# Will this change to a Trainium2 kernel pass its check?

The kernel runs 3 model parts in a row (dino, conformer, roberta) on the 8 cores of one Trainium2 chip. It is written with Tile and Bass and kept as a source tree under src/, which a build step joins into one file. The check builds it, runs it in the instruction-level simulator with the race detector on, and compares the outputs with a reference. The source before the change passes.

## The change

~~~diff
--- a/src/roberta/layers.py
+++ b/src/roberta/layers.py
@@ -6,11 +6,11 @@
 from src.roberta.plan import PAIRS
 from src.roberta.start import start
 from src.roberta.steps import (
-    A, ACT, add, B, down, down_both, exp_table, f_add, f_read, f_residual, f_root, f_scale, f_turn, own_z, POOL, read,
+    A, ACT, add, B, down, down_both, exp_table, f_add, f_read, f_residual, f_root, f_scale, f_turn, first_residual, own_z, POOL, read,
     residual, root, scale, send_down, Steps, turn, w,
 )
 def begin_B(layer):
-    return (own_z(B, 1), own_z(B, 0)) if layer == 0 else (own_z(B, 1),)
+    return (first_residual(B), own_z(B, 1), own_z(B, 0)) if layer == 0 else (own_z(B, 1),)
 def _ffn(k, steps, layer):
     ffn, scratch = steps.ffn, k.consts.scratch
     if layer == 0:
--- a/src/roberta/orders.py
+++ b/src/roberta/orders.py
@@ -11,12 +11,11 @@
     S(A, 1), top(A, 1), S(A, 0), own("w_v", 2), own("w_v", 3), own_out("w_v", on=ACT), peer("w_v", 0),
     peer("w_v", 1), turn_top(A, 1), top(A, 0), turn_top(A, 0), copy_top(A, 0), S(B, 0), top(B, 0), ST(A, 0),
     exps(A, 0), copy_top(A, 1, on=ACT), peer("w_v", 2), peer("w_v", 3), peer_out("w_v", on=ACT), ST(A, 1),
-    exps(A, 1), S(B, 1), PV(A, 0), first_residual(A), first_residual(B),
-    mix(A, 0), turn_top(B, 0), copy_top(B, 0), PV(A, 1), turn_mix(A, 0), copy_mix(A, 0, on=ACT),
+    exps(A, 1), S(B, 1), PV(A, 0), mix(A, 0), turn_top(B, 0), copy_top(B, 0), PV(A, 1), turn_mix(A, 0), copy_mix(A, 0, on=ACT),
     ST(B, 0), exps(B, 0), mix(A, 1), turn_mix(A, 1), copy_mix(A, 1), O(A, 0, 0), O(A, 0, 1),
     send_O(A, 0, on=ACT), O(A, 2, 0), O(A, 2, 1), send_O(A, 2, on=ACT), top(B, 1), turn_top(B, 1),
-    O(A, 3, 0), copy_top(B, 1), own_z(A, 0), own_z(A, 2), ST(B, 1), exps(B, 1), PV(B, 0), O(A, 3, 1), mix(B, 0), send_O(A, 3, on=ACT),
-    own_z(A, 3), turn_mix(B, 0), copy_mix(B, 0, on=ACT), PV(B, 1), mix(B, 1), add(A, 0), w(28), norm_columns, turn_mix(B, 1),
+    O(A, 3, 0), copy_top(B, 1), first_residual(A), own_z(A, 0), own_z(A, 2), ST(B, 1), exps(B, 1), PV(B, 0),
+    O(A, 3, 1), mix(B, 0), send_O(A, 3, on=ACT), own_z(A, 3), turn_mix(B, 0), copy_mix(B, 0, on=ACT), PV(B, 1), mix(B, 1), add(A, 0), w(28), norm_columns, turn_mix(B, 1),
     copy_mix(B, 1, on=ACT), O(B, 1, 0), O(B, 1, 1), send_O(B, 1, on=ACT), add(A, 2), add(A, 3), root(A, on=ACT),
     O(B, 0, 0), O(B, 0, 1), send_O(B, 0, on=ACT), gelu_table, scale(A, 0), warm(2), turn(A, 0), scale(A, 1), turn(A, 1),
     read(A, 4, on=ACT), turn(A, 2), read(A, 0), read(A, 6), read(A, 1), read(A, 7), read(A, 2), read(A, 3),
@@ -38,9 +37,8 @@
         Q_out(B, 1, on=ACT), PV(A, 1), mix(A, 1), turn_mix(A, 0), copy_mix(A, 0, on=ACT), ST(B, 0), exps(B, 0),
         S(B, 1), turn_mix(A, 1), copy_mix(A, 1), O(A, 0, 0), O(A, 0, 1), send_O(A, 0, on=ACT),
         O(A, 2, 0), O(A, 2, 1), send_O(A, 2, on=ACT), top(B, 1), turn_top(B, 1), O(A, 3, 0),
-        copy_top(B, 1), own_z(A, 0), own_z(A, 2), ST(B, 1), exps(B, 1), PV(B, 0), O(A, 3, 1), mix(B, 0), send_O(A, 3, on=ACT), own_z(A, 3), add(A, 0),
-        turn_mix(B, 0), copy_mix(B, 0, on=ACT),
-        warm(1), PV(B, 1), mix(B, 1), warm(1), turn_mix(B, 1), copy_mix(B, 1, on=ACT), add(A, 2),
+        copy_top(B, 1), own_z(A, 0), own_z(A, 2), ST(B, 1), exps(B, 1), PV(B, 0), O(A, 3, 1), mix(B, 0),
+        send_O(A, 3, on=ACT), own_z(A, 3), add(A, 0), turn_mix(B, 0), copy_mix(B, 0, on=ACT), warm(1), PV(B, 1), mix(B, 1), warm(1), turn_mix(B, 1), copy_mix(B, 1, on=ACT), add(A, 2),
         add(A, 3), root(A, on=ACT), scale(A, 0), scale(A, 1), O(B, 1, 0), O(B, 1, 1), send_O(B, 1, on=ACT), gelu_table,
         O(B, 0, 0), O(B, 0, 1), turn(A, 0), turn(A, 1), turn(A, 2), read(A, 0), send_OR(B, 0), w(behind_B), read(A, 1),
         read(A, 6), read(A, 2), read(A, 7), read(A, 4, on=ACT), read(A, 5, on=ACT), read(A, 3), up1(A),
~~~

## Review

The diff moves first_residual(A) later in the list of layer 0 and takes first_residual(B) into begin_B of src/roberta/layers.py. Where are first_residual, begin_B and own_z defined and used in src?

~~~text
$ grep -rnE 'first_residual|begin_B|own_z|f_residual' src
src/roberta/layers.py:9:    A, ACT, add, B, down, down_both, exp_table, f_add, f_read, f_residual, f_root, f_scale, f_turn, own_z, POOL, read,
src/roberta/layers.py:12:def begin_B(layer):
src/roberta/layers.py:13:    return (own_z(B, 1), own_z(B, 0)) if layer == 0 else (own_z(B, 1),)
src/roberta/layers.py:23:    steps(residual(A), *begin_B(layer), add(B, 0), add(B, 1), root(B, on=on), scale(B, 0), scale(B, 1))
src/roberta/layers.py:33:    steps(f_add(A, 0), f_add(A, 1), f_root(A, on=POOL), f_scale(A, 0), f_scale(A, 1), f_residual(A, on=POOL))
src/roberta/layers.py:44:    steps(residual(A), *begin_B(NL - 1), add(B, 0), add(B, 1), root(B, on=POOL), scale(B, 0), scale(B, 1))
src/roberta/start.py:79:def first_residual(k, X):
src/roberta/steps.py:6:from src.roberta.start import first_residual as make_first_residual
src/roberta/steps.py:33:first_residual = step(lambda s, X, on: make_first_residual(s.k, X))
src/roberta/steps.py:44:own_z, _ = both_norms(lambda norm, ch, on: norm.begin(ch))
src/roberta/steps.py:50:residual, f_residual = both_norms(lambda norm, on: norm.residual(on == POOL))
src/roberta/orders.py:2:    A, ACT, add, B, bias_columns, copy_mix, copy_top, exp_table, exps, f_add, f_read, f_residual, f_root, f_scale,
src/roberta/orders.py:3:    f_turn, first_residual, gelu, gelu_table, K, K_out, mix, norm_columns, O, own, own_out, peer, peer_out, POOL,
src/roberta/orders.py:4:    own_z, PV, Q, Q_out, read, root, S, scale, send_down, send_O, send_OR, ST, top, turn, turn_mix, turn_top, up1, up2,
src/roberta/orders.py:14:    exps(A, 1), S(B, 1), PV(A, 0), first_residual(A), first_residual(B),
src/roberta/orders.py:18:    O(A, 3, 0), copy_top(B, 1), own_z(A, 0), own_z(A, 2), ST(B, 1), exps(B, 1), PV(B, 0), O(A, 3, 1), mix(B, 0), send_O(A, 3, on=ACT),
src/roberta/orders.py:19:    own_z(A, 3), turn_mix(B, 0), copy_mix(B, 0, on=ACT), PV(B, 1), mix(B, 1), add(A, 0), w(28), norm_columns, turn_mix(B, 1),
src/roberta/orders.py:32:        f_residual(B, on=POOL), f_read(B, 5, on=ACT), K_out(A, 1, on=ACT), f_read(B, 0), f_read(B, 1), V(B, 0),
src/roberta/orders.py:41:        copy_top(B, 1), own_z(A, 0), own_z(A, 2), ST(B, 1), exps(B, 1), PV(B, 0), O(A, 3, 1), mix(B, 0), send_O(A, 3, on=ACT), own_z(A, 3), add(A, 0),
~~~

first_residual is defined at src/roberta/start.py:79, begin_B is unpacked after residual(A) at layers.py:23 and 44, and own_z calls norm.begin. Which tiles does start.py set?

~~~text
$ cat -n src/roberta/start.py | sed -n '1,80p'
1	from src.common.base import ALU, BF16, P
2	from src.common.constants import spread_diagonal
3	from src.common.order import follow
4	from src.common.vectors import Columns
5	from src.roberta.config import D, DH, DL, KD, KF, NL, VP
6	from src.roberta.plan import keep_tiles
7	class Params:
8	    def __init__(self, k):
9	        self.k, self.rows = k, {}
10	    def _load(self, engine, ring, names, n, width, *layout):
11	        rows = self.k.ring_tile(ring)[0 : n * len(names), 0:width]
12	        columns = Columns(self.k.area("columns"), names[0], [(name, n) for name in names], *layout, rows=rows)
13	        columns.load(engine, self.k.ins)
14	        return columns
15	    def load_qk(self, engine):
16	        self.qk = self._load(engine, "zn", ("b_q", "b_k", "b_v"), NL, DL, DL // P)
17	    def load_ln(self, engine):
18	        self.ln = self._load(engine, "zn", ("g_a", "b_a", "g_m", "b_m"), NL, D, KD)
19	    def load_up(self, engine):
20	        self.up = self._load(engine, "z", ("b_up",), NL * KF, P)
21	    def make(self, *columns):
22	        k = self.k
23	        for c in columns:
24	            ps = k.bank(c.bank_shape(), BF16)
25	            c.turn(k.pe, ps)
26	            c.store(k.nc, ps)
27	            k.banks.release(ps)
28	    def bias(self, name, layer, c, n=1):
29	        at = self.qk.at[name][0] + layer
30	        return self.qk.cols[:, c, at : at + 1] if n == 1 else self.qk.cols[:, c : c + n, at]
31	    def norm_vectors(self, site, layer, kk):
32	        return [self.ln.col(name, layer, tile=kk) for name in (("g_a", "b_a"), ("g_m", "b_m"))[site]]
33	    def _raw(self, p, a, src, accum_op=ALU.bypass):
34	        flat = self.k.raw[:].rearrange("p a d -> p (a d)")
35	        dst = flat[p : p + 1, D * a : D * (a + src.shape[0])]
36	        self.k.nc.gpsimd.dma_start(out=dst, in_=src.flatten().unsqueeze(0), accum_op=accum_op)
37	    def load_raw_rows(self):
38	        ins = self.k.ins
39	        for p, name in ((0, "b_a"), (32, "b_m"), (64, "g_a"), (96, "g_m")):
40	            self._raw(p, 0, ins[name][:, :])
41	        self._raw(0, 0, ins["b_down"][:, :], ALU.add)
42	        self._raw(32, 0, ins["b_o"][1:NL, :], ALU.add)
43	    def broadcast_rows(self, site, layer, behind=None):
44	        k = self.k
45	        for what, p in (("g", (64, 96)[site]), ("s", (0, 32)[site])):
46	            area = k.area("sums" if (site, layer) == (1, NL - 1) else "rows")
47	            t = area.tile([P, D], BF16, name=f"row_{what}{site}{layer}")
48	            last = k.nc.gpsimd.partition_broadcast(t[:], k.raw[p : p + 1, layer, :])
49	            self.rows.setdefault((site, layer), []).append(t)
50	            if behind is not None:
51	                follow(k.tc, last, behind, "leave the SBUF port to DVE")
52	def prepare(k):
53	    k.raw = k.area("slab_1").place([P, 4, D], BF16, "raw")
54	    params = k.params = Params(k)
55	    params.load_qk(k.nc.scalar)
56	    params._raw(0, 3, k.ins["b_o"][0:1, :])
57	    params.load_ln(k.nc.gpsimd)
58	    params.load_raw_rows()
59	    k.bo_row = k.ring_tile("z")
60	    k.nc.gpsimd.partition_broadcast(k.bo_row[:], k.raw[0:1, 3, :])
61	    params.load_up(k.nc.gpsimd)
62	def start(k, before):
63	    nc = k.nc
64	    keep_tiles(k, before.image)
65	    k.exchange.sent("sent", before.flush())
66	    for t in k.v_tiles:
67	        nc.vector.memset(t[:, :, :, DH:VP], 1.0)
68	    for t in k.negm_tiles:
69	        nc.vector.memset(t[:], 0.0)
70	def selector(k):
71	    k.sel = k.area("small").tile([P, 4, P], BF16, name="sel")
72	    for par in range(2):
73	        spread_diagonal(k.nc, k.sel, k.consts.ident, slice(64 * par, 64 * (par + 1)), 4)
74	def bias_columns(k):
75	    selector(k)
76	    k.params.make(k.params.qk)
77	def norm_columns(k):
78	    k.params.make(k.params.ln, k.params.up)
79	def first_residual(k, X):
80	    res = k.res[0, X] = k.area("hidden").tile([P, D], BF16, name="res", bufs=3)
~~~

start.py:79-80 takes a hidden tile named res with bufs=3 and stores it in k.res; start.py:59-60 puts bo_row in ring z. The body goes on below line 80. What does it read and write, and which engine runs it?

~~~text
$ cat -n src/roberta/start.py | sed -n '79,110p'
79	def first_residual(k, X):
80	    res = k.res[0, X] = k.area("hidden").tile([P, D], BF16, name="res", bufs=3)
81	    k.nc.vector.tensor_tensor(out=res[:], in0=k.x_in[:, X, :], in1=k.bo_row[:], op=ALU.add)
~~~

start.py:53-61 and 80 use ring_tile, bo_row, the area hidden, k.res and k.raw. Where is each of these defined, placed and used in src?

~~~text
$ grep -rnE 'ring_tile|bo_row|"hidden"|\.res\b|\.raw\b|"slab_1"|"z"|"zn"' src
src/roberta/layers.py:75:    out = k.fin[X] = k.area("hidden").tile([P, D], BF16, name="res", bufs=3)
src/roberta/norm.py:19:        self.z = k.ring_tile("z")
src/roberta/norm.py:23:        self.turns = Turn(k, lambda: k.ring_tile("zn"), vectors, lambda kk: dst[:, kk, half(X)])
src/roberta/norm.py:27:        mine, res = self.k.u[self.site, self.X][:, cols], self.k.res[self.site, self.X][:, cols]
src/roberta/norm.py:60:        res = k.area("hidden").tile([P, D], BF16, name="res", bufs=3)
src/roberta/norm.py:63:        k.res[1 - self.site, self.X] = res
src/roberta/config.py:19:        self.u, self.res, self.fin = {}, {}, {}
src/roberta/config.py:30:    def ring_tile(self, name):
src/roberta/start.py:11:        rows = self.k.ring_tile(ring)[0 : n * len(names), 0:width]
src/roberta/start.py:16:        self.qk = self._load(engine, "zn", ("b_q", "b_k", "b_v"), NL, DL, DL // P)
src/roberta/start.py:18:        self.ln = self._load(engine, "zn", ("g_a", "b_a", "g_m", "b_m"), NL, D, KD)
src/roberta/start.py:20:        self.up = self._load(engine, "z", ("b_up",), NL * KF, P)
src/roberta/start.py:34:        flat = self.k.raw[:].rearrange("p a d -> p (a d)")
src/roberta/start.py:48:            last = k.nc.gpsimd.partition_broadcast(t[:], k.raw[p : p + 1, layer, :])
src/roberta/start.py:53:    k.raw = k.area("slab_1").place([P, 4, D], BF16, "raw")
src/roberta/start.py:59:    k.bo_row = k.ring_tile("z")
src/roberta/start.py:60:    k.nc.gpsimd.partition_broadcast(k.bo_row[:], k.raw[0:1, 3, :])
src/roberta/start.py:80:    res = k.res[0, X] = k.area("hidden").tile([P, D], BF16, name="res", bufs=3)
src/roberta/start.py:81:    k.nc.vector.tensor_tensor(out=res[:], in0=k.x_in[:, X, :], in1=k.bo_row[:], op=ALU.add)
src/roberta/attention.py:121:            out=k.u[0, X][:, cols], in0=k.res[0, X][:, cols], scalar=0.5, in1=ps[:], op0=ALU.mult, op1=ALU.add
src/roberta/ffn.py:15:            self.hT = self.k.area("hidden").tile([P, KF, T], BF16, name="hT")
src/roberta/ffn.py:74:            out=u[:, col(ch)], in0=k.res[1, X][:, col(ch)], scalar=0.5, in1=ps[:], op0=ALU.mult, op1=ALU.add
~~~

first_residual runs one nc.vector add of k.x_in and k.bo_row into res (start.py:81). k.res is read at norm.py:27 and attention.py:121, norm.py:19 and 60 take z and res, and norm.py:63 stores res in k.res. Which norm step takes each of these tiles?

~~~text
$ cat -n src/roberta/norm.py | sed -n '1,75p'
1	from src.common.base import ALU, BF16, P
2	from src.common.norm import Stats, column, rstd_by_exp, rstd_by_newton, rstd_by_pow
3	from src.common.turn import Turn
4	from src.roberta.config import D, EPS, KEYS, col, half
5	def send_sums(k, site, X, ch, u, last=False):
6	    key = KEYS[ch]
7	    rows = lambda side: slice(64 * (1 - side), 64 * (2 - side)) if last else slice(0, P)
8	    dst = k.recv[2 * site + X]
9	    copy = (lambda side: dst[rows(side), col(ch)], lambda side: u[rows(side), col(ch)])
10	    k.exchange.to_pair(f"sums{site}{X}{key}", copy, sent=f"sent{X}{key}", sources=[u[:, col(ch)]], aside=last)
11	def receive_sums(k, site, X, ch):
12	    dst = k.recv[2 * site + X]
13	    k.exchange.wait(f"sums{site}{X}{KEYS[ch]}", [dst[:, col(ch)]])
14	    return dst[:, col(ch)]
15	class Norm:
16	    PARTS = (range(0, 4), range(4, 6), range(6, 8))
17	    def __init__(self, k, site, layer, X):
18	        self.k, self.site, self.layer, self.X = k, site, layer, X
19	        self.z = k.ring_tile("z")
20	        self.stats = Stats(k.nc, k.area("small"), 3)
21	        dst = k.x_T if site else k.y_T
22	        vectors = lambda kk: k.params.norm_vectors(site, layer, kk)
23	        self.turns = Turn(k, lambda: k.ring_tile("zn"), vectors, lambda kk: dst[:, kk, half(X)])
24	        self.banks, self.begun = {}, set()
25	    def begin(self, ch):
26	        z, cols = self.z[:, col(ch)], col(ch)
27	        mine, res = self.k.u[self.site, self.X][:, cols], self.k.res[self.site, self.X][:, cols]
28	        self.k.nc.vector.tensor_tensor(out=z, in0=mine, in1=res, op=ALU.add)
29	        self.begun.add(ch)
30	    def add(self, ch):
31	        z = self.z[:, col(ch)]
32	        mine = z if ch in self.begun else self.k.u[self.site, self.X][:, col(ch)]
33	        self.k.nc.vector.tensor_tensor(out=z, in0=mine, in1=receive_sums(self.k, self.site, self.X, ch), op=ALU.add)
34	        self.stats.count(z)
35	    def aggregate(self, on):
36	        k, small = self.k, self.k.area("small")
37	        self.moments()
38	        if on == "GpSimd":
39	            self.rstd = rstd_by_pow(k.nc, small, self.var, EPS, k.consts.minus_half)
40	        elif on == "ACT":
41	            self.rstd = column(small, "rstd")[:]
42	            rstd_by_exp(k.nc, self.rstd, self.var, k.consts.eps[EPS])
43	        else:
44	            self.rstd = rstd_by_newton(k.nc, small, self.var, EPS)
45	    def moments(self):
46	        self.mean, self.var = self.stats.moments(bufs=2)
47	    def normalize(self, ch):
48	        self.normalized = self.turns.normalize(col(ch), self.z[:, col(ch)], (self.mean, self.rstd))
49	    def transpose(self, part):
50	        kks = self.PARTS[part]
51	        self.banks[kks[-1]] = ps = self.k.bank([P, len(kks), P], BF16)
52	        self.turns.turn(kks, ps)
53	    def evacuate(self, kk, on_act):
54	        self.turns.read(kk, on_act)
55	        if kk in self.banks:
56	            self.k.banks.release(self.banks.pop(kk))
57	    def residual(self, on_pool):
58	        k, eng = self.k, self.k.nc.gpsimd if on_pool else self.k.nc.vector
59	        gain, shift = k.params.rows[self.site, self.layer]
60	        res = k.area("hidden").tile([P, D], BF16, name="res", bufs=3)
61	        eng.tensor_tensor(out=res[:], in0=self.turns.xh[:], in1=gain[:], op=ALU.mult)
62	        eng.tensor_tensor(out=res[:], in0=res[:], in1=shift[:], op=ALU.add)
63	        k.res[1 - self.site, self.X] = res
~~~

The grep showed attention.py:121 reading k.res[0, X], norm.py:27 reading k.res at a site, and config.py:30 defining ring_tile. In which function does attention.py:121 run, as O(A, 0, 0) precedes the moved first_residual(A)?

~~~text
$ cat -n src/roberta/attention.py | sed -n '85,140p'
85	        for i in range(4):
86	            pair, par = divmod(i, 2)
87	            probs, values = self.pT[X, g][:, par, pair], self.v[:, :, 4 * g + i, 0 : DH + 1]
88	            k.pe.sum(ps[:, i, 0 : DH + 1], lambda kc: probs[:, kc, :], lambda kc: values[:, kc, :], range(2))
89	    def divide(self, X, g):
90	        k, nc = self.k, self.k.nc
91	        ps = self.ps["pv", X, g]
92	        mix = self.mix[X, g] = k.area("small").tile([P, 256], BF16, name="mix", bufs=2)
93	        rec = k.area("small").tile([P, 4], F32, name="rec", bufs=2)
94	        nc.vector.reciprocal(rec[:], ps[:, :, DH])
95	        divide(nc, mix[:].rearrange("p (h e) -> p h e", h=4), ps[:, :, 0:DH], rec[:])
96	        k.banks.release(ps)
97	    def mix_T(self, X, g):
98	        k = self.k
99	        if X not in self.mixT:
100	            self.mixT[X] = k.area("small").tile([P, KO, P], BF16, name="mixT", bufs=2)
101	        ps = self.ps["xT", X, g] = k.bank([P, 2, P], BF16)
102	        k.pe.transpose_tiles(lambda j: ps[:, j, :], lambda j: self.mix[X, g][:, P * j : P * (j + 1)], range(2))
103	    def mix_T_evac(self, X, g, on_act):
104	        k, ps = self.k, self.ps["xT", X, g]
105	        for j in range(2):
106	            bias = k.params.bias("b_v", self.layer, 2 * g + j)
107	            affine(k.nc, on_act, self.mixT[X][:, 2 * g + j, :], ps[:, j, :], shift=bias)
108	        k.banks.release(ps)
109	    def _o_bank(self, X, ch):
110	        self.ps["o", X, ch] = self.k.bank([P, COLS[ch][1] - COLS[ch][0]])
111	        return self.ps["o", X, ch]
112	    def o_mm(self, X, ch, g):
113	        if X not in self.o:
114	            weight, mix = lambda kk: o(self.k, self.layer, kk), lambda kk: self.mixT[X][:, kk, :]
115	            self.o[X] = ColumnSums(self.k, COLS, lambda ch: self._o_bank(X, ch), mix, weight)
116	        for kk in (2 * g, 2 * g + 1):
117	            self.o[X].mm(ch, kk, kk == KO - 1)
118	    def o_send_residual(self, X, ch):
119	        k, cols, ps = self.k, self.o[X].cols(ch), self.ps["o", X, ch]
120	        k.nc.vector.scalar_tensor_tensor(
121	            out=k.u[0, X][:, cols], in0=k.res[0, X][:, cols], scalar=0.5, in1=ps[:], op0=ALU.mult, op1=ALU.add
122	        )
123	        k.banks.release(ps)
124	        send_sums(k, 0, X, ch, k.u[0, X])
125	    def o_send(self, X, ch, on_act=True):
126	        k = self.k
127	        k.evacuate(k.u[0, X][:, self.o[X].cols(ch)], self.ps["o", X, ch], on_act)
128	        send_sums(k, 0, X, ch, k.u[0, X])
~~~

The grep pointed to config.py:30 for ring_tile, which gives bo_row at start.py:59 and z at norm.py:19. How many buffers does each ring have?

~~~text
$ cat -n src/roberta/config.py | sed -n '1,60p'
1	from src.common.base import BF16, F32, P
2	from src.common.evacuate import copy
3	from src.common.machine import Layer
4	NL = 3
5	T = 256
6	D = 1024
7	H = 8
8	DH = 64
9	DL = H * DH
10	F = 2048
11	KD, KO, KF = D // P, DL // P, F // P
12	VP = 66
13	EPS = 1e-5
14	SCALE = 0.125
15	class Roberta(Layer):
16	    name = "roberta"
17	    def __init__(self, m, ins, out):
18	        super().__init__(m, ins, out)
19	        self.u, self.res, self.fin = {}, {}, {}
20	        self.banks = self.arena.free_banks(4)
21	    def bank(self, shape, dtype=F32, n=1):
22	        return self.banks.take(shape, dtype, n)
23	    def warm(self, n):
24	        ps = self.bank([P, 512])
25	        self.pe.warm(n, ps[:])
26	        self.banks.release(ps)
27	    def evacuate(self, out, ps, on_act, view=None):
28	        copy(self.nc, on_act, out, view(ps) if view else ps[:])
29	        self.banks.release(ps)
30	    def ring_tile(self, name):
31	        return self.area("rings").tile([P, D], BF16, name=name, bufs=2)
32	def half(X):
33	    return slice(P * X, P * (X + 1))
34	COLS = [(0, 512), (512, 1024), (512, 768), (768, 1024), (512, 896), (896, 1024)]
35	KEYS = (0, 1, 1, 3, 1, 3)
36	def col(ch):
37	    return slice(*COLS[ch])
38	def input_shard_spec() -> dict[str, tuple]:
39	    return {
40	        "w_q": (None, None, "hbm"),
41	        "w_k": (None, None, "hbm"),
42	        "w_v": (None, None, "hbm"),
43	        "b_q": (None, "hbm"),
44	        "b_k": (None, "hbm"),
45	        "b_v": (None, "hbm"),
46	        "w_o": (None, "hbm", None),
47	        "w_up": (None, None, "hbm"),
48	        "b_up": (None, "hbm"),
49	        "w_down": (None, "hbm", None),
50	    }
~~~

Ring z has bufs=2 (config.py:31). Its takers are bo_row, up rows and norm.z (start.py:59, 11 and 20, norm.py:19). The hazard: z for A needs a slot of ring z while bo_row still holds one until first_residual(B). Does steps.py create a Norm at the first own_z?

~~~text
$ cat -n src/roberta/steps.py | sed -n '1,75p'
1	from src.common.base import ACTF
2	from src.roberta.attention import Attention
3	from src.roberta.ffn import Ffn
4	from src.roberta.norm import Norm
5	from src.roberta.start import bias_columns as make_bias_columns
6	from src.roberta.start import first_residual as make_first_residual
7	from src.roberta.start import norm_columns as make_norm_columns
8	A, B = 0, 1
9	ACT, POOL = "ACT", "GpSimd"
10	def step(emit):
11	    return lambda *at, on=None: lambda s: emit(s, *at, on)
12	def both_norms(emit):
13	    return [step(lambda s, X, *at, site=site: emit(s.norm_of(site, X), *at)) for site in range(2)]
14	V = step(lambda s, X, i, on: s.att.v_mm(X, (2 * i, 2 * i + 1)))
15	K = step(lambda s, X, c, on: s.att.qk_mm("w_k", X, (c,)))
16	Q = step(lambda s, X, c, on: s.att.qk_mm("w_q", X, (c,)))
17	S = step(lambda s, X, g, on: s.att.scores(X, g))
18	turn_top = step(lambda s, X, g, on: s.att.max_T(X, g))
19	ST = step(lambda s, X, g, on: s.att.probs_mm(X, g))
20	PV = step(lambda s, X, g, on: s.att.values(X, g))
21	turn_mix = step(lambda s, X, g, on: s.att.mix_T(X, g))
22	O = step(lambda s, X, ch, g, on: s.att.o_mm(X, ch, g))
23	up1 = step(lambda s, X, on: s.ffn.up_first(X))
24	up2 = step(lambda s, X, b, on: s.ffn.up_second(X, b))
25	down = step(lambda s, X, ch, i, on: s.ffn.down_mm(X, ch, range(4 * i, 4 * i + 4)))
26	down_both = step(lambda s, X, i, on: s.ffn.down_both(X, range(4 * i, 4 * i + 4)))
27	own = step(lambda s, name, i, on: s.k.hand_over.own.piece(name, i))
28	peer = step(lambda s, name, i, on: s.k.hand_over.peer.piece(name, i))
29	exps = step(lambda s, X, g, on: s.att.probs_exp(X, g))
30	gelu = step(lambda s, X, c, on: s.ffn.gelu_four(X, *divmod(c, 4)))
31	top = step(lambda s, X, g, on: s.att.row_max(X, g))
32	mix = step(lambda s, X, g, on: s.att.divide(X, g))
33	first_residual = step(lambda s, X, on: make_first_residual(s.k, X))
34	send_OR = step(lambda s, X, ch, on: s.att.o_send_residual(X, ch))
35	send_down = step(lambda s, X, ch, on: s.ffn_side().ffn.down_send(X, ch))
36	own_out = step(lambda s, name, on: s.k.hand_over.own.store(s.att, name, on == ACT))
37	peer_out = step(lambda s, name, on: s.k.hand_over.peer.store(s.att, name, on == ACT))
38	V_out = step(lambda s, X, on: s.att.v_evac(X, on == ACT))
39	K_out = step(lambda s, X, g, on: s.att.qk_evac("w_k", X, g, on == ACT))
40	Q_out = step(lambda s, X, g, on: s.att.qk_evac("w_q", X, g, on == ACT))
41	copy_top = step(lambda s, X, g, on: s.att.max_T_evac(X, g, on == ACT))
42	copy_mix = step(lambda s, X, g, on: s.att.mix_T_evac(X, g, on == ACT))
43	send_O = step(lambda s, X, ch, on: s.att.o_send(X, ch, on == ACT))
44	own_z, _ = both_norms(lambda norm, ch, on: norm.begin(ch))
45	add, f_add = both_norms(lambda norm, ch, on: norm.add(ch))
46	root, f_root = both_norms(lambda norm, on: norm.aggregate(on))
47	scale, f_scale = both_norms(lambda norm, ch, on: norm.normalize(ch))
48	turn, f_turn = both_norms(lambda norm, part, on: norm.transpose(part))
49	read, f_read = both_norms(lambda norm, kk, on: norm.evacuate(kk, on == ACT))
50	residual, f_residual = both_norms(lambda norm, on: norm.residual(on == POOL))
51	w = lambda n: lambda s: s.k.stream.burst(n, s.k.pe.last)
52	warm = lambda n: lambda s: s.k.warm(n)
53	exp_table = lambda s: s.k.nc.scalar.preload_act_table_set("natural_log_exp_and_others")
54	gelu_table = lambda s: s.k.table(ACTF.Gelu_apprx_tanh)
55	bias_columns = lambda s: make_bias_columns(s.k)
56	norm_columns = lambda s: make_norm_columns(s.k)
57	class Steps:
58	    def __init__(self, k, layer, prev):
59	        self.k, self.layer, self.prev = k, layer, prev
60	        self.att, self.ffn = Attention(k, layer), Ffn(k, layer)
61	        self.norms = {}
62	    def norm(self, site, X):
63	        if (site, X) not in self.norms:
64	            self.norms[site, X] = Norm(self.k, site, self.layer, X)
65	        return self.norms[site, X]
66	    def norm_of(self, site, X):
67	        return (self.ffn_side() if site else self).norm(site, X)
68	    def ffn_side(self):
69	        return self if self.ffn.started or self.prev is None else self.prev
70	    def __call__(self, *order):
71	        for emit in order:
72	            emit(self)
~~~

norm.py:19 takes z through k.area, and start.py:81 reads k.x_in. Where are area, place, tile and x_in defined?

~~~text
$ grep -rnE 'x_in\b|def area|def tile\b|def tile\(|def place|tile_pool|release|class Area|bufs=bufs' src
src/common/norm.py:5:        self.st = area.tile([P, groups, 6], F32, name=f"stats{groups}", bufs=bufs)
src/common/norm.py:10:        self.mv = self.area.tile([P, 2], F32, name="mv", bufs=bufs)
src/common/norm.py:21:    return area.tile([P, 1], F32, name=name, bufs=bufs)
src/common/arena.py:34:class Area:
src/common/arena.py:39:    def tile(self, shape, dtype, name, tag=None, bufs=1):
src/common/arena.py:53:    def place(self, shape, dtype, name, byte=0, **how):
src/common/arena.py:68:    def release(self, t):
src/common/arena.py:90:    def area(self, name):
src/common/machine.py:33:    def area(self, name):
src/common/softmax.py:15:        self.column = lambda name, i: area.tile([P, 1], F32, name=name, bufs=bufs[i])
src/build.py:181:    def place(name):
src/roberta/norm.py:56:            self.k.banks.release(self.banks.pop(kk))
src/roberta/config.py:26:        self.banks.release(ps)
src/roberta/config.py:29:        self.banks.release(ps)
src/roberta/start.py:27:            k.banks.release(ps)
src/roberta/start.py:81:    k.nc.vector.tensor_tensor(out=res[:], in0=k.x_in[:, X, :], in1=k.bo_row[:], op=ALU.add)
src/roberta/hand_over.py:40:        k.banks.release(ps)
src/roberta/hand_over.py:45:        self.k, k.x_in = k, room.place([P, 2, D], BF16, "x_in")
src/roberta/hand_over.py:50:        return [self.k.x_in, self.peer.turned]
src/roberta/hand_over.py:67:        to_both = lambda r: [(to, self.k.x_in[:, r % 2, :], rows[:], "x_rows") for to in (r ^ 1, r)]
src/roberta/hand_over.py:69:        self.k.exchange.wait("x_rows", [self.k.x_in])
src/roberta/attention.py:42:        k.banks.release(ps)
src/roberta/attention.py:54:        self.k.banks.release(s)
src/roberta/attention.py:81:        k.banks.release(st)
src/roberta/attention.py:96:        k.banks.release(ps)
src/roberta/attention.py:108:        k.banks.release(ps)
src/roberta/attention.py:123:        k.banks.release(ps)
src/roberta/ffn.py:36:            k.banks.release(ps)
src/roberta/ffn.py:46:            k.banks.release(ps)
src/roberta/ffn.py:57:            k.banks.release(t)
src/roberta/ffn.py:76:        k.banks.release(ps)
src/conformer/conv.py:45:def place_halo(c, group, u, on_act):
~~~

start.py:81 would read bo_row after norm.py:19 has taken a third z tile from two buffers. Where does docs describe the release of a rotated tile and a use after it?

~~~text
$ grep -rnE '(released|after release|stale|deadlock|Deadlock|overwritten|use.after|implicit.*release)' docs
(library or docs, not printed)
~~~

steps.py:62-65 creates a Norm at its first use, so z for A is taken at own_z(A, 0), before first_residual(B). x_in is placed at hand_over.py:45. The grep pointed to Area.tile at arena.py:39 and place at 53. How is the slot of a ring tile given out?

~~~text
$ cat -n src/common/arena.py | sed -n '1,80p'
1	from typing import NamedTuple
2	from src.common.base import BYTES, F32
3	SBUF_BYTES = 212832
4	ALIGN = 32
5	BANK_BYTES = 2048
6	N_BANKS = 8
7	class Span(NamedTuple):
8	    at: int
9	    size: int
10	    first: str
11	    last: str
12	class Banks(NamedTuple):
13	    first: int
14	    width: int = 1
15	    places: int = 1
16	def size_of(shape, dtype):
17	    n = BYTES[dtype]
18	    for s in shape[1:]:
19	        n *= s
20	    return -(-n // ALIGN) * ALIGN
21	def check_plan(spans, banks, when):
22	    for stage, plan in banks.items():
23	        taken = [b for first, width, places in plan.values() for b in range(first, first + width * places)]
24	        if len(taken) > len(set(taken)) or max(taken, default=0) >= N_BANKS:
25	            raise ValueError(f"stage {stage} has too many PSUM banks, or uses one twice")
26	    seen = []
27	    for name, (at, size, first, last) in spans.items():
28	        if at % ALIGN or at < 0 or at + size > SBUF_BYTES or when[first] > when[last]:
29	            raise ValueError(f"area {name} is misplaced")
30	        for other, lo, hi, a, b in seen:
31	            if at < hi and lo < at + size and when[first] <= b and a <= when[last]:
32	                raise ValueError(f"areas {name} and {other} share bytes in one stage")
33	        seen.append((name, at, at + size, when[first], when[last]))
34	class Area:
35	    def __init__(self, arena, name):
36	        self.arena, self.name = arena, name
37	        self.at, self.size, self.first, self.last = arena.plan[name]
38	        self.used, self.places = 0, {}
39	    def tile(self, shape, dtype, name, tag=None, bufs=1):
40	        n, tag = size_of(shape, dtype), tag or name
41	        if tag not in self.places:
42	            self.places[tag] = (self.room(n * bufs)[1], n, bufs)
43	        byte, size, bufs = self.places[tag]
44	        if n > size or (bufs > 1 and n < size):
45	            raise ValueError(f"{name} has another size than the first tile {tag}")
46	        return self.place(shape, dtype, name, byte, **({} if bufs == 1 else {"tag": f"{self.name}.{tag}", "bufs": bufs}))
47	    def room(self, size, byte=None):
48	        if byte is None:
49	            byte, self.used = self.used, self.used + size
50	        if byte + size > self.size:
51	            raise ValueError(f"area {self.name} has no room for {size} bytes at {byte}")
52	        return self, byte
53	    def place(self, shape, dtype, name, byte=0, **how):
54	        self.room(size_of(shape, dtype) * how.get("bufs", 1), byte)
55	        self.arena.check_stage(self)
56	        return self.arena.sbuf.tile(shape, dtype, name=name, offset=self.at + byte, **how)
57	class FreeBanks:
58	    def __init__(self, pool, first):
59	        self.pool, self.free, self.held = pool, [(first + i) % N_BANKS for i in range(N_BANKS)], {}
60	    def take(self, shape, dtype=F32, n=1):
61	        starts = [b for b in self.free if n == 1 or (b % 2 == 0 and b + 1 in self.free)]
62	        first = min(starts, key=lambda b: max(self.free.index(b + i) for i in range(n)))
63	        for i in range(n):
64	            self.free.remove(first + i)
65	        t = bank_tile(self.pool, shape, dtype, f"b{first}", first, n)
66	        self.held[id(t)] = (t, range(first, first + n))
67	        return t
68	    def release(self, t):
69	        self.free.extend(self.held.pop(id(t))[1])
70	    def order(self):
71	        ((_, (held,)),) = self.held.values()
72	        self.free.sort(key=lambda b: (b // 2 != held // 2, b))
73	def bank_tile(pool, shape, dtype, name, first, width, **how):
74	    if size_of(shape, dtype) > width * BANK_BYTES or first + width > N_BANKS:
75	        raise ValueError(f"{name} does not fit into its PSUM banks")
76	    return pool.tile(shape, dtype, name=name, offset=first * BANK_BYTES, **how)
77	class Arena:
78	    def __init__(self, tc, stack, spans, banks, stages):
79	        self.stages = {s: i for i, s in enumerate(stages)}
80	        check_plan(spans, banks, self.stages)
~~~

The docs grep pointed to 02-tile.md line 206. It says of a manual_schedule region that the compile stops with a deadlock when, in the written order, a slot is wanted by one instruction and given back only by a later one of the same engine. What does that page say of a slot that an older tile still uses?

~~~text
$ grep -rnE 'slot|rotat|last use|bufs|written order|old tile' docs/trainium-docs/programming-models/02-tile.md
(library or docs, not printed)
~~~

arena.py:39-56 passes the ring's tag and two buffers to Tile. The Tile page says of tiles placed with offset= (which auto_bufs ignores) that the first write to such a tile is held back until earlier-written tiles that share its bytes are no longer used. It also says that in a manual_schedule region a slot needed by an instruction and freed only by a later one of the same engine stops the compile. The scheduling mode, x_in's span and Tile's slot code stayed unread. Does the check confirm the cycle?

## Verdict

1. The change leaves first_residual(A) before own_z(A, 0), but moves first_residual(B) from the layer 0 list to begin_B, after residual(A) (layers.py:23).
2. Ring z has two buffers (config.py:31). bo_row takes it first (start.py:59), the up rows second (start.py:61, 20, 11). The Norm of A takes it third, at its first step own_z(A, 0) (steps.py:62-65, norm.py:19).
3. Before, both vector adds that read bo_row (start.py:81) were emitted ahead of own_z(A, 0), so bo_row's slot could pass to z.
4. Now first_residual(B) reads bo_row on nc.vector after own_z(A, 0), an nc.vector add that writes z (norm.py:28). z waits for that later read, and the read stands behind the write on the same engine. The Tile page says that such an order stops the compile where a manual_schedule region fixes the order of that engine.
5. The other slot is no way out: the up rows are read by norm_columns (start.py:77-78), listed after turn_mix(B, 0). That transpose needs mix(B, 0), a vector step (attention.py:94-95) after own_z(A, 0).
6. The res reads are safe in order: own_z(A) follows first_residual(A), own_z(B) follows first_residual(B), and layer 0 uses send_O, which does not read res (attention.py:125-128).
7. Open: x_in's bytes (hand_over.py:45) at the later read, the res rotation at three buffers, and the fixed engine order, which is likely but unread. The slot cycle weighs most.

Forecast: deadlock.

## The check

~~~text
tile_stack_dino_conformer_roberta.py: 50 modules, 3618 lines
E   concourse.bass_interp.DeadlockException: Deadlock detected!
E   Tile z_16451 (needed by I-16453, InstTensorTensor from src/roberta/norm.py:28) is waiting for a slot of tag 'roberta.rings.z' of pool 'arena' (bufs=2); all of that tag's slots are held by z_13483, z_13485.
E   If the tiles on a line above must be live at the same time, raise bufs= for their tag or give some of them another tag.
E   If tiles on the same bytes must be live at the same time, give one of them other bytes, for example with offset= or a larger ring window.
Core 0 deadlocked waiting for tile slot z_16451 (space=SB, bytes=262144, tag=Some("roberta.rings.z_arena_95")) in I-16453
(cores stuck: [0]; every core's waits and its program are in check.log)
1 failed
~~~

## Finding the cause

The check refused the build: z at norm.py:28 waits for a slot of roberta.rings.z, held by two older tiles. hand_over.py:45 places x_in in a room. Which area is that room, and what spans does the plan give rings, small, rows, hidden and slab areas?

~~~text
$ grep -rnE 'Span\(|room\b|hand_over|"rings"|"rows"|"small"' src/roberta
src/roberta/layers.py:74:    nc, z, (gain, shift), small = k.nc, norm.z, k.params.rows[1, NL - 1], k.area("small")
src/roberta/norm.py:20:        self.stats = Stats(k.nc, k.area("small"), 3)
src/roberta/norm.py:36:        k, small = self.k, self.k.area("small")
src/roberta/config.py:31:        return self.area("rings").tile([P, D], BF16, name=name, bufs=2)
src/roberta/start.py:46:            area = k.area("sums" if (site, layer) == (1, NL - 1) else "rows")
src/roberta/start.py:71:    k.sel = k.area("small").tile([P, 4, P], BF16, name="sel")
src/roberta/hand_over.py:44:        room = k.area("slab_0")
src/roberta/hand_over.py:45:        self.k, k.x_in = k, room.place([P, 2, D], BF16, "x_in")
src/roberta/hand_over.py:46:        own, peer = (room.place([P, KD, P], BF16, f"turned_{n}", (4 + 2 * i) * 1024) for i, n in enumerate(("own", "peer")))
src/roberta/hand_over.py:48:        k.hand_over = self
src/roberta/plan.py:9:    "roberta.rings": Span(2048, 8192, "mlp_2", "layer_2"),
src/roberta/plan.py:10:    "roberta.small": Span(10240, 11136, "layer_0", "layer_2"),
src/roberta/plan.py:11:    "roberta.columns": Span(21376, 1152, "mlp_2", "layer_2"),
src/roberta/plan.py:12:    "roberta.rows": Span(38912, 20480, "layer_0", "layer_2"),
src/roberta/plan.py:13:    "roberta.sums": Span(75776, 16384, "layer_0", "layer_2"),
src/roberta/plan.py:14:    "roberta.values": Span(100352, 4608, "layer_0", "layer_2"),
src/roberta/plan.py:15:    "roberta.features": Span(162304, 13664, "layer_0", "layer_2"),
src/roberta/plan.py:16:    "roberta.hidden": Span(192352, 20480, "layer_0", "layer_2"),
src/roberta/plan.py:17:    "roberta.slab_0": Span(92160, 8192, "conv", "layer_2"),
src/roberta/plan.py:18:    "roberta.slab_1": Span(175968, 8192, "mlp_2", "layer_2"),
src/roberta/plan.py:19:    "roberta.slab_2": Span(104960, 49152, "mlp_2", "layer_2"),
src/roberta/plan.py:20:    "roberta.slab_8": Span(59392, 16384, "mlp_2", "layer_2"),
src/roberta/plan.py:21:    "roberta.slab_10": Span(184160, 8192, "mlp_2", "layer_2"),
src/roberta/plan.py:22:    "roberta.slab_11": Span(154112, 8192, "mlp_2", "layer_2"),
src/roberta/plan.py:23:    "roberta.slab_12": Span(22528, 16384, "layer_0", "layer_2"),
src/roberta/plan.py:35:    *GATHERS, "rows", "sent",
src/roberta/plan.py:38:    sums, small = k.area("sums"), k.area("small")
src/roberta/plan.py:47:    rooms = cycle([room for room in k.arena.rooms(SLAB, *SLABS)])
src/roberta/steps.py:27:own = step(lambda s, name, i, on: s.k.hand_over.own.piece(name, i))
src/roberta/steps.py:28:peer = step(lambda s, name, i, on: s.k.hand_over.peer.piece(name, i))
src/roberta/steps.py:36:own_out = step(lambda s, name, on: s.k.hand_over.own.store(s.att, name, on == ACT))
src/roberta/steps.py:37:peer_out = step(lambda s, name, on: s.k.hand_over.peer.store(s.att, name, on == ACT))
src/roberta/attention.py:61:        t = self.mT[X, g] = self.k.area("small").tile([P, P], BF16, name="mT", bufs=2)
src/roberta/attention.py:78:        p = self.pT[X, g] = k.area("small").tile([P, 2, 2, 2, P], BF16, name="pT", bufs=2)
src/roberta/attention.py:92:        mix = self.mix[X, g] = k.area("small").tile([P, 256], BF16, name="mix", bufs=2)
src/roberta/attention.py:93:        rec = k.area("small").tile([P, 4], F32, name="rec", bufs=2)
src/roberta/attention.py:100:            self.mixT[X] = k.area("small").tile([P, KO, P], BF16, name="mixT", bufs=2)
~~~

x_in at hand_over.py:45 is read by first_residual at start.py:81. In which area is it placed?

~~~text
$ cat -n src/roberta/hand_over.py | sed -n '40,75p'
40	        k.banks.release(ps)
41	class HandOver:
42	    sems = ["turned0", "turned1", "x_rows"]
43	    def __init__(self, k):
44	        room = k.area("slab_0")
45	        self.k, k.x_in = k, room.place([P, 2, D], BF16, "x_in")
46	        own, peer = (room.place([P, KD, P], BF16, f"turned_{n}", (4 + 2 * i) * 1024) for i, n in enumerate(("own", "peer")))
47	        self.own, self.peer = Tokens(k, own, 0), Tokens(k, peer, 1)
48	        k.hand_over = self
49	    def shared(self):
50	        return [self.k.x_in, self.peer.turned]
51	    def group(self, s, rows):
52	        k, own = self.k, self.own
53	        ps = k.bank([P, 2, P], BF16)
54	        k.pe.transpose_tiles(lambda j: ps[:, j, :], lambda j: rows[:, P * j : P * (j + 1)], range(2))
55	        k.evacuate(own.turned[:, 2 * s : 2 * s + 2, :], ps, True)
56	        if s % 2:
57	            ktiles = slice(2 * s - 2, 2 * s + 2)
58	            sem, there = f"turned{s // 2}", self.peer.turned[:, ktiles, :]
59	            k.exchange.to_pair(sem, (there, own.turned[:, ktiles, :]), sent="sent")
60	            k.exchange.wait(sem, [there])
61	        if s:
62	            own.piece("w_q", s - 1)
63	        own.piece("w_k", s)
64	        if s == GROUPS - 1:
65	            own.piece("w_q", s)
66	    def send_rows(self, rows):
67	        to_both = lambda r: [(to, self.k.x_in[:, r % 2, :], rows[:], "x_rows") for to in (r ^ 1, r)]
68	        self.k.exchange.send(to_both, "sent")
69	        self.k.exchange.wait("x_rows", [self.k.x_in])
~~~

The order list in src/roberta/orders.py shows where first_residual(A) now stands. Where in the changed layer 0 list can first_residual(B) be put in ahead of own_z(A, 0)?

~~~text
$ cat -n src/roberta/orders.py | sed -n '1,30p'
1	from src.roberta.steps import (
2	    A, ACT, add, B, bias_columns, copy_mix, copy_top, exp_table, exps, f_add, f_read, f_residual, f_root, f_scale,
3	    f_turn, first_residual, gelu, gelu_table, K, K_out, mix, norm_columns, O, own, own_out, peer, peer_out, POOL,
4	    own_z, PV, Q, Q_out, read, root, S, scale, send_down, send_O, send_OR, ST, top, turn, turn_mix, turn_top, up1, up2,
5	    V, V_out, w, warm,
6	)
7	FIRST = (
8	    bias_columns, peer("w_k", 0), peer("w_q", 0), peer("w_k", 1), peer("w_q", 1), own_out("w_k"),
9	    own_out("w_q", on=ACT), w(10), exp_table, peer("w_k", 2), peer("w_k", 3), peer_out("w_k"), peer("w_q", 2),
10	    peer("w_q", 3), peer_out("w_q", on=ACT), own("w_v", 0), own("w_v", 1),
11	    S(A, 1), top(A, 1), S(A, 0), own("w_v", 2), own("w_v", 3), own_out("w_v", on=ACT), peer("w_v", 0),
12	    peer("w_v", 1), turn_top(A, 1), top(A, 0), turn_top(A, 0), copy_top(A, 0), S(B, 0), top(B, 0), ST(A, 0),
13	    exps(A, 0), copy_top(A, 1, on=ACT), peer("w_v", 2), peer("w_v", 3), peer_out("w_v", on=ACT), ST(A, 1),
14	    exps(A, 1), S(B, 1), PV(A, 0), mix(A, 0), turn_top(B, 0), copy_top(B, 0), PV(A, 1), turn_mix(A, 0), copy_mix(A, 0, on=ACT),
15	    ST(B, 0), exps(B, 0), mix(A, 1), turn_mix(A, 1), copy_mix(A, 1), O(A, 0, 0), O(A, 0, 1),
16	    send_O(A, 0, on=ACT), O(A, 2, 0), O(A, 2, 1), send_O(A, 2, on=ACT), top(B, 1), turn_top(B, 1),
17	    O(A, 3, 0), copy_top(B, 1), first_residual(A), own_z(A, 0), own_z(A, 2), ST(B, 1), exps(B, 1), PV(B, 0),
18	    O(A, 3, 1), mix(B, 0), send_O(A, 3, on=ACT), own_z(A, 3), turn_mix(B, 0), copy_mix(B, 0, on=ACT), PV(B, 1), mix(B, 1), add(A, 0), w(28), norm_columns, turn_mix(B, 1),
19	    copy_mix(B, 1, on=ACT), O(B, 1, 0), O(B, 1, 1), send_O(B, 1, on=ACT), add(A, 2), add(A, 3), root(A, on=ACT),
20	    O(B, 0, 0), O(B, 0, 1), send_O(B, 0, on=ACT), gelu_table, scale(A, 0), warm(2), turn(A, 0), scale(A, 1), turn(A, 1),
21	    read(A, 4, on=ACT), turn(A, 2), read(A, 0), read(A, 6), read(A, 1), read(A, 7), read(A, 2), read(A, 3),
22	    up1(A), read(A, 5, on=ACT), up2(A, 0), up2(A, 1), up2(A, 2), gelu(A, 4), gelu(A, 5), gelu(A, 6), gelu(A, 0),
23	    gelu(A, 1), gelu(A, 7), up2(A, 3), gelu(A, 12), gelu(A, 8), gelu(A, 9), gelu(A, 2), gelu(A, 3), gelu(A, 13),
24	    gelu(A, 10), gelu(A, 14), gelu(A, 15), gelu(A, 11),
25	)
26	def attention(first, behind_B):
27	    return (
28	        send_down(B, 3), V(A, 0), Q(A, 2), w(first), Q(A, 0), K(A, 2), V(A, 1), K(A, 0), V(A, 2), Q(A, 1),
29	        K(A, 1), Q(A, 3), Q_out(A, 0, on=ACT), f_add(B, 0), f_add(B, 2), f_add(B, 3), f_root(B, on=ACT), f_scale(B, 0),
30	        f_turn(B, 0), f_scale(B, 1), V(A, 3), f_turn(B, 1), f_read(B, 4, on=ACT), K(A, 3), f_turn(B, 2),
~~~

begin_B stands at layers.py:12 and is used at lines 23 and 44. Which steps run between the layer 0 list and begin_B?

~~~text
$ cat -n src/roberta/layers.py | sed -n '1,50p'
1	from src.common.base import ALU, BF16, F32, P
2	from src.common.evacuate import affine
3	from src.common.norm import INVERSE_ROOT, normalize, rstd_by_act, scale_first, scale_last
4	from src.roberta.config import D, EPS, NL, T, col
5	from src.roberta.orders import FIRST, attention
6	from src.roberta.plan import PAIRS
7	from src.roberta.start import start
8	from src.roberta.steps import (
9	    A, ACT, add, B, down, down_both, exp_table, f_add, f_read, f_residual, f_root, f_scale, f_turn, first_residual, own_z, POOL, read,
10	    residual, root, scale, send_down, Steps, turn, w,
11	)
12	def begin_B(layer):
13	    return (first_residual(B), own_z(B, 1), own_z(B, 0)) if layer == 0 else (own_z(B, 1),)
14	def _ffn(k, steps, layer):
15	    ffn, scratch = steps.ffn, k.consts.scratch
16	    if layer == 0:
17	        for row in ((0, 0), (1, 0), (0, 1), (1, 1), (0, 2), (1, 2)):
18	            k.params.broadcast_rows(*row, behind=steps.norm(0, A).normalized)
19	        k.nc.gpsimd.tensor_tensor(out=scratch[:, 0:1], in0=scratch[:, 0:1], in1=scratch[:, 0:1], op=ALU.add)
20	    else:
21	        steps(w(8))
22	    on = POOL if layer else None
23	    steps(residual(A), *begin_B(layer), add(B, 0), add(B, 1), root(B, on=on), scale(B, 0), scale(B, 1))
24	    steps(
25	        down_both(A, 0), down_both(A, 1), turn(B, 0), read(B, 0), read(B, 1), read(B, 2), read(B, 3), turn(B, 1),
26	        turn(B, 2), read(B, 4), read(B, 5), read(B, 6), read(B, 7), down_both(A, 2),
27	    )
28	    ffn.up(1, range(0, 2))
29	    steps(down_both(A, 3), send_down(A, 0), send_down(A, 1), residual(B))
30	    ffn.up(1, range(2, 4))
31	    steps(w(12))
32	    ffn.up_pipeline(1, range(4, 9))
33	    steps(f_add(A, 0), f_add(A, 1), f_root(A, on=POOL), f_scale(A, 0), f_scale(A, 1), f_residual(A, on=POOL))
34	    ffn.up(1, range(9, 10))
35	    ffn.up_pipeline(1, range(10, 15))
36	    ffn.up(1, range(15, 16))
37	    steps(
38	        exp_table, down(B, 0, 0), down(B, 0, 1), down(B, 0, 2), down(B, 0, 3), send_down(B, 0), f_turn(A, 0),
39	        f_read(A, 0), f_read(A, 1), f_read(A, 2), f_read(A, 3), f_turn(A, 1), f_turn(A, 2), f_read(A, 4, on=ACT),
40	        f_read(A, 5, on=ACT), f_read(A, 6, on=ACT), f_read(A, 7, on=ACT), down(B, 2, 0), down(B, 2, 1),
41	        down(B, 2, 2), down(B, 2, 3), send_down(B, 2), down(B, 3, 0), down(B, 3, 1), down(B, 3, 2), down(B, 3, 3),
42	    )
43	def _ffn_last(k, steps):
44	    steps(residual(A), *begin_B(NL - 1), add(B, 0), add(B, 1), root(B, on=POOL), scale(B, 0), scale(B, 1))
45	    steps(
46	        down(A, 0, 0), down(A, 0, 1), down(A, 0, 2), down(A, 0, 3), send_down(A, 0), turn(B, 0), read(B, 0),
47	        read(B, 1), read(B, 2), read(B, 3), turn(B, 1), turn(B, 2), read(B, 4), read(B, 5), read(B, 6), read(B, 7),
48	    )
49	    steps(
50	        down(A, 1, 0), down(A, 1, 1), down(A, 1, 2), down(A, 1, 3), send_down(A, 1), residual(B), f_add(A, 0),
~~~

The lines show x_in in slab_0 (hand_over.py:44-45), w(28) at orders.py:18 after the first own_z steps, and first_residual(B) in layers.py:13. Whether w(28) writes slab_0 was not read. Does the kernel pass with first_residual(B) emitted directly after first_residual(A), before own_z(A, 0)?

The message names z at norm.py:28, waiting for one of the two slots of roberta.rings.z (config.py:31). The Norm of A takes that third z at own_z(A, 0), orders.py:17. The slots are likely held by bo_row (start.py:59) and the up rows (start.py:20), the two earlier takers. bo_row is last read by first_residual(B) (start.py:81), which layers.py:13 now emits after own_z(A, 0) on the same vector engine. The up rows are read by norm_columns (orders.py:18), listed after mix(B, 0), a vector step behind own_z(A, 0). So neither slot is freed. The line that set it off is layers.py:13. The cure emits first_residual(B) beside first_residual(A), ahead of own_z(A, 0); both stay later than before the change, behind mix(A, 0) and mix(A, 1), and before w(28).

~~~diff
--- a/src/roberta/layers.py
+++ b/src/roberta/layers.py
@@ -6,11 +6,11 @@
 from src.roberta.plan import PAIRS
 from src.roberta.start import start
 from src.roberta.steps import (
-    A, ACT, add, B, down, down_both, exp_table, f_add, f_read, f_residual, f_root, f_scale, f_turn, first_residual, own_z, POOL, read,
+    A, ACT, add, B, down, down_both, exp_table, f_add, f_read, f_residual, f_root, f_scale, f_turn, own_z, POOL, read,
     residual, root, scale, send_down, Steps, turn, w,
 )
 def begin_B(layer):
-    return (first_residual(B), own_z(B, 1), own_z(B, 0)) if layer == 0 else (own_z(B, 1),)
+    return (own_z(B, 1), own_z(B, 0)) if layer == 0 else (own_z(B, 1),)
 def _ffn(k, steps, layer):
     ffn, scratch = steps.ffn, k.consts.scratch
     if layer == 0:
--- a/src/roberta/orders.py
+++ b/src/roberta/orders.py
@@ -14,7 +14,7 @@
     exps(A, 1), S(B, 1), PV(A, 0), mix(A, 0), turn_top(B, 0), copy_top(B, 0), PV(A, 1), turn_mix(A, 0), copy_mix(A, 0, on=ACT),
     ST(B, 0), exps(B, 0), mix(A, 1), turn_mix(A, 1), copy_mix(A, 1), O(A, 0, 0), O(A, 0, 1),
     send_O(A, 0, on=ACT), O(A, 2, 0), O(A, 2, 1), send_O(A, 2, on=ACT), top(B, 1), turn_top(B, 1),
-    O(A, 3, 0), copy_top(B, 1), first_residual(A), own_z(A, 0), own_z(A, 2), ST(B, 1), exps(B, 1), PV(B, 0),
+    O(A, 3, 0), copy_top(B, 1), first_residual(A), first_residual(B), own_z(A, 0), own_z(A, 2), ST(B, 1), exps(B, 1), PV(B, 0),
     O(A, 3, 1), mix(B, 0), send_O(A, 3, on=ACT), own_z(A, 3), turn_mix(B, 0), copy_mix(B, 0, on=ACT), PV(B, 1), mix(B, 1), add(A, 0), w(28), norm_columns, turn_mix(B, 1),
     copy_mix(B, 1, on=ACT), O(B, 1, 0), O(B, 1, 1), send_O(B, 1, on=ACT), add(A, 2), add(A, 3), root(A, on=ACT),
     O(B, 0, 0), O(B, 0, 1), send_O(B, 0, on=ACT), gelu_table, scale(A, 0), warm(2), turn(A, 0), scale(A, 1), turn(A, 1),
~~~

The build should pass, since both readers of bo_row come before z for A takes its slot, and x_in is read before w(28) as in the old order. The outputs should match the reference, because the same values are computed and only their place in the vector order differs.

~~~text
tile_stack_dino_conformer_roberta.py: 50 modules, 3618 lines
Relative error of output 0 in the simulator: 3.045e-03
Relative error of output 1 in the simulator: 4.780e-03
Relative error of output 2 in the simulator: 7.146e-03
1 passed
~~~

The fix was run again with one part left out at a time (lines of the changed kernel):
- src/roberta/layers.py:9: not needed, the check passes without it.
- src/roberta/layers.py:13: needed; without it: E   concourse.bass_interp.DeadlockException: Deadlock detected!
- src/roberta/orders.py:17: needed; without it: E   KeyError: (0, 1)

What is left of the fix, which passes:

~~~diff
--- a/src/roberta/layers.py
+++ b/src/roberta/layers.py
@@ -10,7 +10,7 @@
     residual, root, scale, send_down, Steps, turn, w,
 )
 def begin_B(layer):
-    return (first_residual(B), own_z(B, 1), own_z(B, 0)) if layer == 0 else (own_z(B, 1),)
+    return (own_z(B, 1), own_z(B, 0)) if layer == 0 else (own_z(B, 1),)
 def _ffn(k, steps, layer):
     ffn, scratch = steps.ffn, k.consts.scratch
     if layer == 0:
--- a/src/roberta/orders.py
+++ b/src/roberta/orders.py
@@ -14,7 +14,7 @@
     exps(A, 1), S(B, 1), PV(A, 0), mix(A, 0), turn_top(B, 0), copy_top(B, 0), PV(A, 1), turn_mix(A, 0), copy_mix(A, 0, on=ACT),
     ST(B, 0), exps(B, 0), mix(A, 1), turn_mix(A, 1), copy_mix(A, 1), O(A, 0, 0), O(A, 0, 1),
     send_O(A, 0, on=ACT), O(A, 2, 0), O(A, 2, 1), send_O(A, 2, on=ACT), top(B, 1), turn_top(B, 1),
-    O(A, 3, 0), copy_top(B, 1), first_residual(A), own_z(A, 0), own_z(A, 2), ST(B, 1), exps(B, 1), PV(B, 0),
+    O(A, 3, 0), copy_top(B, 1), first_residual(A), first_residual(B), own_z(A, 0), own_z(A, 2), ST(B, 1), exps(B, 1), PV(B, 0),
     O(A, 3, 1), mix(B, 0), send_O(A, 3, on=ACT), own_z(A, 3), turn_mix(B, 0), copy_mix(B, 0, on=ACT), PV(B, 1), mix(B, 1), add(A, 0), w(28), norm_columns, turn_mix(B, 1),
     copy_mix(B, 1, on=ACT), O(B, 1, 0), O(B, 1, 1), send_O(B, 1, on=ACT), add(A, 2), add(A, 3), root(A, on=ACT),
     O(B, 0, 0), O(B, 0, 1), send_O(B, 0, on=ACT), gelu_table, scale(A, 0), warm(2), turn(A, 0), scale(A, 1), turn(A, 1),
~~~

## Why

Tile's scheduler stopped the build: z of norm.py:28 waits for a slot of roberta.rings.z, whose two slots older tiles hold. The message gives the holders by number; by the source they are bo_row (start.py:59) and the rows of load_up (start.py:20). The change put first_residual(B), a vector add that reads bo_row (start.py:81), behind own_z(A, 0), the vector add that writes z. norm_columns, which reads the up rows, is also listed later. With first_residual(B) directly before own_z(A, 0) the check passed; with begin_B's copy left in as well, it deadlocked, though that run's printed line names no tile. In these runs the build deadlocked when a first_residual(B) was emitted after own_z(A, 0), and the check passed when both first_residual steps stood only before it.

Read before the verdict: src/roberta/start.py:1-80, src/roberta/start.py:79-110, src/roberta/norm.py:1-75, src/roberta/attention.py:85-140, src/roberta/config.py:1-60, src/roberta/steps.py:1-75, src/common/arena.py:1-80.
